# Will this change to a Trainium2 kernel pass its check?

The kernel runs 3 model parts in a row (fnetl, yuan, dsdec) on the 8 cores of one Trainium2 chip. It is written with Tile and Bass and kept as a source tree under src/, which a build step joins into one file. The check builds it, runs it in the instruction-level simulator with the race detector on, and compares the outputs with a reference. The source before the change passes.

## The change

~~~diff
--- a/src/common/plan.py
+++ b/src/common/plan.py
@@ -149,8 +149,8 @@
     "Y2T": ("W8", 0, (128, 8, 24, 2), bf),
     "SG3": ("W9", 0, (128, 6, 24), bf),
     "GT3": ("W2", 0, (128, 2, 6, 24), f32),
-    "FR0": ("B", 0, (128, 8, 192), bf),
-    "FR1": ("B", 3072, (128, 8, 192), bf),
+    "FR0": ("D", 0, (128, 8, 192), bf),
+    "FR1": ("D", 3072, (128, 8, 192), bf),
     "FS0": ("W9", 576, (128, 8, 24), bf),
     "FS1": ("W9", 960, (128, 8, 24), bf),
     "HID3": ("W9", 1344, (128, 6, 24), bf),
--- a/src/dsdec/loads.py
+++ b/src/dsdec/loads.py
@@ -26,6 +26,6 @@
     src = ins["dsdec_w_o"]
     out[4:4] = [Load("WO3", a["WO3"], a["WO3"][:, h, :], src[128 * h : 128 * h + 128, :]) for h in range(2)]
     wd, src = a["WDN"], ins["dsdec_w_down"]
-    out += [Load(f"WD3:{k // 3}", wd, wd[:, k, :], src[128 * k : 128 * k + 128, :]) for k in range(5)]
-    return out + [Load("WD3:1", wd, wd[: HID - 640, 5, :], src[640:HID, :])]
+    out += [Load("WD3", wd, wd[:, k, :], src[128 * k : 128 * k + 128, :]) for k in range(5)]
+    return out + [Load("WD3", wd, wd[: HID - 640, 5, :], src[640:HID, :])]
 
--- a/src/dsdec/stage_attend.py
+++ b/src/dsdec/stage_attend.py
@@ -91,10 +91,13 @@
                 p, lat = prt[:MINE, t, 32 * b : 32 * b + 32], a["LNB"][:MINE, :]
             ins = nc.tensor.matmul(out, p, lat, start=t == 0, stop=t == TILES)
     return pe.tick(ins)
-def run(kit):
+def run(kit, meanwhile):
     nc, a, pe, act, dve = kit.nc, kit.arena, kit.pe, kit.act, kit.dve
     with kit.section("dsdec_attend") as s:
         kit.stream.feed(until="WU3:3", after=(kit.pool, kit.pool.tick(nc.gpsimd.nop())))
+        for part in range(2):
+            kit.pool.tick(nc.gpsimd.memset(a[f"FR{part}"][:], 0.0))
+        s.ends(kit.pool, *a.get("FR0", "FR1"))
         placed = place_queries(kit, (0, 1))
         new_token.latent_row(kit, 5, 6)
         made = new_token.key_column(kit, 7)
@@ -103,16 +106,12 @@
         s.ends(pe, a["GQ"])
         counts = [scores(kit, half) for half in range(2)]
         s.ends(pe, *a.get(*(f"{name}{b}" for name in ("LATT", "ROTT") for b in range(MINE))))
-        pe.hold(nc.gpsimd, counts[1])
-        kit.pool.chain()
-        for part in range(2):
-            kit.pool.tick(nc.gpsimd.memset(a[f"FR{part}"][:], 0.0))
-        s.ends(kit.pool, *a.get("FR0", "FR1"))
         maximum(kit, 0, counts[0])
         turned = new_token.turned(kit, made, 7, 3)
         maximum(kit, 1, counts[1])
         dve.hold(nc.tensor, turned)
         maximum(kit, 2, new_score(kit))
+        meanwhile(s)
         done, fresh, rate = softmax(kit)
         pe.hold(nc.scalar, context(kit, done, fresh))
         dve.hold(nc.scalar)
--- a/src/dsdec/stage_out.py
+++ b/src/dsdec/stage_out.py
@@ -4,7 +4,6 @@
 def run(kit):
     nc, a, pe, act, dve = kit.nc, kit.arena, kit.pe, kit.act, kit.dve
     with kit.section("dsdec_out") as s:
-        kit.stream.feed(until="WD3:0", after=(kit.pool, kit.pool.tick(nc.gpsimd.nop())))
         turned = a.bank(2, 2 * KC * B, dtype=mybir.dt.bfloat16).rearrange("p (h k t) -> p h k t", h=2, k=KC)
         for head in range(2):
             for k in range(KC):
--- a/src/fnetl/stage_ffn.py
+++ b/src/fnetl/stage_ffn.py
@@ -88,7 +88,7 @@
     with kit.section("fnetl_even_up") as s:
         folds = FoldHalves(kit, ("WK", range(KD)))
         up(kit, EVEN, (4, 5, 6, 7), lambda m: folds.steps(2))
-        kit.stream.feed(until="WQ", after=(pe, 3))
+        kit.stream.feed(until="WV", after=(pe, 2))
         nc.scalar.preload_act_table_set(norm.TABLES)
         s.ends_all(pe, act)
         s.last()
--- a/src/schedule.py
+++ b/src/schedule.py
@@ -90,7 +90,7 @@
     stage_queries.run(kit)
     send(scatter_tokens(a["QS"][:], a["GQ"][:]))
     stage_cache.turn(kit, 1, (1, 2, 3, 6, 7))
-    stage_attend.run(kit)
+    stage_attend.run(kit, lambda s: stage_finish.summed(kit, s, 0))
     kit.tc.no_sync_barrier()
     contexts = [scatter_rows(a["CTX"][32 * b : 32 * b + 16, :], a["GC"][8 * b : 8 * b + 8]) for b in range(3)]
     rows = rows_to_root(kit, 1, a["Y1R"][:], lambda rows: rows.rearrange("t (h f) -> (t h) f", h=2))
@@ -98,6 +98,7 @@
     products = [gather(flat(a[f"OS{h}"]), a[f"GO{h}"][:]) for h in range(2)]
     with kit.exchange.over(*(part.dst for part in (*contexts, *products, rows, *sums))):
         send(*contexts)
+        stage_finish.second(kit)
         stage_out.run(kit)
         kit.exchange.start(*products)
         stage_finish.run(kit)
--- a/src/yuan/attend.py
+++ b/src/yuan/attend.py
@@ -83,25 +83,29 @@
         p.raw(j)
     s.ends(pe, *a.get("GZ", "WK", "WQ"))
     p.scale_tables()
-    for j in range(4):
-        p.product(j)
-    folds.steps(KZ)
+    p.product(0)
+    p.product(1)
+    folds.steps(2)
+    p.product(2)
+    folds.steps(2)
+    p.product(3)
     p.turn(0)
     p.turn(1)
     p.turn_leaves(0, act)
     p.turn_leaves(1, act)
     p.rates(4)
     p.turn(2)
+    folds.steps(2)
     p.turn_leaves(2, act)
-    dve.hold(nc.tensor, p.by_block)
-    act.hold(nc.tensor, p.rates_out)
-    dve.hold(nc.tensor, folds.added[-1])
-    p.values(0)
-    p.values_leave(0, act)
+    folds.steps(2)
     act.hold(nc.tensor, p.turned[1][1])
     dve.hold(nc.tensor, p.products[2])
     heads[0].score()
+    dve.hold(nc.tensor, folds.added[-1])
+    act.hold(nc.tensor, p.rates_out)
+    p.values(0)
     heads[0].maxima()
+    p.values_leave(0, act)
     p.turn(3)
     p.turn_leaves(3, dve)
     heads[0].exponentials()
--- a/src/yuan/stage_finish.py
+++ b/src/yuan/stage_finish.py
@@ -2,14 +2,21 @@
 from src.common import fold
 from src.yuan.config import KZ, ROWS
 ADD = mybir.AluOpType.add
+BANKS = (7, 0)
+def summed(kit, s, part):
+    fold.receive(kit, s, f"IN{part}", BANKS[part], first=True)
+def second(kit):
+    with kit.section("yuan_fold") as s:
+        summed(kit, s, 1)
+        s.last()
+        s.ends(kit.pe, kit.arena["CB"])
+        s.ends_all(kit.pe)
 def run(kit):
     nc, a, pe, act, dve = kit.nc, kit.arena, kit.pe, kit.act, kit.dve
     with kit.section("yuan_finish") as s:
-        y, full = a["Y1T"], [fold.receive(kit, s, f"IN{part}", part, first=True) for part in range(2)]
-        kit.stream.feed(until="WD3:1", after=(pe, 2))
+        y = a["Y1T"]
         for part in range(2):
-            bank = a.bank(part, 320).rearrange("p (m t) -> p m t", m=KZ)
-            pe.hold(nc.vector, full[part])
+            bank = a.bank(BANKS[part], 320).rearrange("p (m t) -> p m t", m=KZ)
             n = dve.tick(nc.vector.tensor_tensor(y[:, :, :, part], bank, a["X2"][:, KZ * part : KZ * part + KZ, :], ADD))
         dve.hold(nc.tensor, n)
         rows = a.bank(2, 1024, rows=2 * ROWS, dtype=mybir.dt.bfloat16)
@@ -17,6 +24,7 @@
             both = y[:, j].rearrange("p t h -> p (t h)")
             ins = nc.tensor.transpose(rows[:, 128 * j : 128 * j + 128], both, a["CB"][:, :128])
         pe.hold(nc.scalar, pe.tick(ins))
+        kit.stream.feed(until="WD3", after=(pe, pe.n))
         act.tick(nc.scalar.copy(a["Y1R"][:], rows))
         s.ends(act, a["Y1R"])
         s.last()
~~~

## Review

The change moves FR0 and FR1 from region B to region D, clears them earlier, moves the fold of IN0 into the attend stage in bank 7 and that of IN1 into a new section in bank 0, and alters three stream feeds. This opens src/common/plan.py, lines 81 to 160: which tiles of the last phase share region D with FR0 and FR1?

~~~text
$ cat -n src/common/plan.py | sed -n '81,160p'
81	    "WQ": ("B", 0, (128, 16, 256), bf),
82	    "WK": ("B", 8192, (128, 16, 256), bf),
83	    "WV": ("B", 16384, (128, 16, 256), bf),
84	    "WO": ("B", 24576, (128, 2, 2048), bf),
85	    "WDN": ("C", 0, (128, 6, 2048), bf),
86	    "ZR": ("W12", 0, (128, 8, 40), bf),
87	    "LNZ": ("K", 4960, (128, 80), f32),
88	    "RATEZ": ("W9", 0, (128, 8, 40), f32),
89	    "CRS": ("W1", 0, (128, 2, 320), f32),
90	    "GZ": ("C", 2560, (128, 8, 320), bf),
91	    "GZC": ("C", 7680, (128, 8, 320), bf),
92	    "PTT": ("D", 0, (128, 2, 3, 320), bf),
93	    "V": ("D", 3840, (128, 3, 256), bf),
94	    "P": ("D", 5376, (128, 2, 3, 320), bf),
95	    "QK": ("D", 9216, (128, 4, 320), bf),
96	    "AB0": ("D", 11776, (128, 2, 2, 320), bf),
97	    "AB1": ("W6", 0, (128, 2, 2, 320), bf),
98	    "MIX": ("D", 14336, (128, 2, 320), bf),
99	    "X2": ("W1", 0, (128, 16, 40), f32),
100	    "GT": ("W2", 0, (128, 2, 2, 320), bf),
101	    "RATE": ("W7", 0, (128, 8, 40), f32),
102	    "SQ2": ("W2", 2560, (128, 16, 40), bf),
103	    "H2T0": ("W2", 3840, (128, 8, 40), bf),
104	    "H2T1": ("W2", 4480, (128, 8, 40), bf),
105	    "HID": ("W6", 0, (128, 6, 320), bf),
106	    "SG": ("W9", 0, (128, 2, 320), bf),
107	    "Y1T": ("W8", 0, (128, 8, 40, 2), bf),
108	    "Y1R": ("W11", 0, (80, 1024), bf),
109	    "XM": ("W11", 0, (128, 16, 24), bf),
110	    "P240": ("W7", 0, (128, 8, 24), bf),
111	    "P241": ("W7", 384, (128, 8, 24), bf),
112	    "WG3": ("A", 0, (128, 16, 684), bf),
113	    "WU3": ("A", 21888, (128, 16, 684), bf),
114	    "LATT0": ("B", 0, (128, 4, 1024), bf),
115	    "LATT1": ("B", 8192, (128, 4, 1024), bf),
116	    "LATT2": ("B", 16384, (128, 4, 1024), bf),
117	    "ROTT0": ("B", 24576, (128, 1024), bf),
118	    "ROTT1": ("B", 26624, (128, 1024), bf),
119	    "ROTT2": ("B", 28672, (128, 1024), bf),
120	    "WQ3": ("D", 0, (128, 16, 384), bf),
121	    "WKV": ("W14", 0, (128, 16, 72), bf),
122	    "LAT0": ("F", 0, (128, 8, 512), bf),
123	    "LAT1": ("F", 8192, (128, 8, 512), bf),
124	    "LAT2": ("F", 16384, (128, 8, 512), bf),
125	    "ROT0": ("F", 24576, (128, 8, 64), bf),
126	    "ROT1": ("F", 25600, (128, 8, 64), bf),
127	    "ROT2": ("F", 26624, (128, 8, 64), bf),
128	    "WUK": ("H", 0, (128, 4, 256), bf),
129	    "WUV": ("H", 2048, (128, 4, 256), bf),
130	    "WUKT": ("B", 30720, (128, 2, 512), bf),
131	    "WO3": ("H", 4096, (128, 2, 2048), bf),
132	    "GX0": ("W2", 0, (128, 8, 192), bf),
133	    "GX1": ("W2", 3072, (128, 8, 192), bf),
134	    "X3T": ("W12", 0, (128, 16, 24), bf),
135	    "GO0": ("OUT", 0, (128, 8, 192), bf),
136	    "GO1": ("OUT", 3072, (128, 8, 192), bf),
137	    "SQQ": ("W9", 0, (128, 16, 24), bf),
138	    "HQ0": ("W9", 768, (128, 8, 24), bf),
139	    "HQ1": ("W9", 1152, (128, 8, 24), bf),
140	    "X4": ("W1", 0, (128, 16, 24), f32),
141	    "DR": ("W2", 0, (128, 576), f32),
142	    "SQ3": ("W2", 2560, (128, 16, 24), bf),
143	    "H3T": ("W2", 3840, (128, 16, 24), bf),
144	    "PR": ("W6", 0, (128, 1040), bf),
145	    "PRT": ("W6", 2080, (128, 9, 96), bf),
146	    "CTX": ("W6", 3808, (128, 512), bf),
147	    "OS0": ("W7", 0, (128, 8, 24), bf),
148	    "OS1": ("W7", 384, (128, 8, 24), bf),
149	    "Y2T": ("W8", 0, (128, 8, 24, 2), bf),
150	    "SG3": ("W9", 0, (128, 6, 24), bf),
151	    "GT3": ("W2", 0, (128, 2, 6, 24), f32),
152	    "FR0": ("B", 0, (128, 8, 192), bf),
153	    "FR1": ("B", 3072, (128, 8, 192), bf),
154	    "FS0": ("W9", 576, (128, 8, 24), bf),
155	    "FS1": ("W9", 960, (128, 8, 24), bf),
156	    "HID3": ("W9", 1344, (128, 6, 24), bf),
157	    "Y2R0": ("W11", 0, (48, 512), bf),
158	    "Y2R1": ("W11", 2048, (48, 512), bf),
159	    "QS": ("OUT", 0, (24, 1224), bf),
160	    "GQ": ("OUT", 2464, (24, 1224), bf),
~~~

Line 120 of plan.py places WQ3 at D 0, 16 times 384 two-byte values, so FR0 at D 0 and FR1 at D 3072 both lie inside it. The same plan lines leave open who reads WQ3 and who releases it before the clears of FR0 and FR1. This searches the whole of src/ for WQ3, FR0, FR1 and computed FR names: which stages load, read, clear, send and end these tiles?

~~~text
$ grep -rnE 'WQ3|FR0|FR1|"FR|f"FR|FR\{' src
src/schedule.py:97:    sums = [to_root(flat(a[f"FS{h}"]), a[f"FR{h}"][:], lambda r, h=h: a[f"FR{h}"][:, r, :], own=False) for h in range(2)]
src/common/plan.py:120:    "WQ3": ("D", 0, (128, 16, 384), bf),
src/common/plan.py:152:    "FR0": ("B", 0, (128, 8, 192), bf),
src/common/plan.py:153:    "FR1": ("B", 3072, (128, 8, 192), bf),
src/dsdec/stage_finish.py:12:                got = a[f"FR{part}"][:, r, :] if r else own
src/dsdec/stage_finish.py:29:        s.ends(pe, *a.get("FR0", "FR1", "FS0", "FS1", "CB", "Y2T"))
src/dsdec/stage_attend.py:109:            kit.pool.tick(nc.gpsimd.memset(a[f"FR{part}"][:], 0.0))
src/dsdec/stage_attend.py:110:        s.ends(kit.pool, *a.get("FR0", "FR1"))
src/dsdec/loads.py:21:    out += layout.load(kit, "WQ3", "dsdec_w_q")
src/dsdec/stage_queries.py:30:                w = a["WQ3"][:, HALF * part + k, first : first + count]
src/dsdec/stage_queries.py:61:        s.ends(pe, *a.get("CB", "WQ3", "WKV", "HQ0", "SQQ", "ONES_B"))
src/dsdec/stage_queries.py:106:        s.ends(pe, *a.get("CB", "SQQ", "ONES_B", "HQ1", "WQ3", "WKV", "WUKT", "QB", "M3"))
~~~

The plan lines say nothing of order between stages. This opens src/schedule.py: in which order do the queries, attend, fold, out and finish stages run, and which exchange or barrier stands between them?

~~~text
$ cat -n src/schedule.py | sed -n '40,118p'
40	def fnetl(kit):
41	    a, exchange = kit.arena, kit.exchange
42	    stage_rows.partial(kit)
43	    exchange.send(to_partner(lambda rank: a["PS"][:, 1 - rank % 2], a["PX"][:]))
44	    stage_rows.run(kit)
45	    with exchange.over(*a.get("IN0", "IN1")):
46	        odd, even = halves(kit, "X1B")
47	        exchange.send(odd)
48	        stage_ffn.odd(kit)
49	        exchange.send(even)
50	    with exchange.over(*a.get("SUM0", "GZ", "RATEZ", "SUME")):
51	        exchange.send(scatter(a["OUT0"][:], a["SUM0"][:]))
52	        stage_ffn.even_up(kit)
53	        prepare.turn_angles(kit, (2, 3))
54	        stage_norm.run(kit)
55	        exchange.send(gather(flat(a["ZR"]), a["GZ"][:]), gather(a["LNZ"][:, 40:80], a["RATEZ"][:]))
56	        stage_ffn.even_down(kit)
57	        exchange.send(scatter(a["OUT1"][:], a["SUME"][:]))
58	def yuan(kit):
59	    a, exchange, send = kit.arena, kit.exchange, kit.exchange.send
60	    with exchange.over(*a.get("SUM0", "SUM1", "IN0", "IN1", "RATE")):
61	        sums, inputs = [list(parts) for parts in (scatter_parts(kit), halves(kit, "H2T"))]
62	        stage_attention.run(kit)
63	        exchange.start(sums[0])
64	        exchange.arrive(block=True)
65	        exchange.start(sums[1])
66	        exchange.arrive()
67	        stage_norm.even(kit)
68	        yuan_norm.run(kit, 0)
69	        exchange.start(inputs[0])
70	        stage_norm.even_scaled(kit)
71	        stage_cache.turn(kit, 2, (4, 7, 5, 6))
72	        stage_norm.rows(kit, 0)
73	        yuan_norm.run(kit, 1)
74	        exchange.start(inputs[1])
75	        yuan_norm.rates(kit)
76	        exchange.start(gather(a["LNR"][:, 80:120], a["RATE"][:]))
77	        exchange.arrive(1)
78	        yuan_ffn.first(kit)
79	        exchange.arrive()
80	    send(rows_to_root(kit, 0, a["Y0R"][:80, :], lambda rows: rows))
81	    store(kit, kit.nc.gpsimd, 0)
82	    yuan_ffn.run(kit, dsdec_loads.keys(kit))
83	    last_rows = [gather(flat(a[f"P24{part}"]), a[f"GX{part}"][:]) for part in range(2)]
84	    rows = [scatter(a[f"OUT{part}"][:], a[f"IN{part}"][:]) for part in range(2)]
85	    send(*(x for pair in zip(last_rows, rows) for x in pair))
86	def dsdec(kit):
87	    nc, a, send = kit.nc, kit.arena, kit.exchange.send
88	    stage_cache.run(kit, 0)
89	    stage_queries.first(kit)
90	    stage_queries.run(kit)
91	    send(scatter_tokens(a["QS"][:], a["GQ"][:]))
92	    stage_cache.turn(kit, 1, (1, 2, 3, 6, 7))
93	    stage_attend.run(kit)
94	    kit.tc.no_sync_barrier()
95	    contexts = [scatter_rows(a["CTX"][32 * b : 32 * b + 16, :], a["GC"][8 * b : 8 * b + 8]) for b in range(3)]
96	    rows = rows_to_root(kit, 1, a["Y1R"][:], lambda rows: rows.rearrange("t (h f) -> (t h) f", h=2))
97	    sums = [to_root(flat(a[f"FS{h}"]), a[f"FR{h}"][:], lambda r, h=h: a[f"FR{h}"][:, r, :], own=False) for h in range(2)]
98	    products = [gather(flat(a[f"OS{h}"]), a[f"GO{h}"][:]) for h in range(2)]
99	    with kit.exchange.over(*(part.dst for part in (*contexts, *products, rows, *sums))):
100	        send(*contexts)
101	        stage_out.run(kit)
102	        kit.exchange.start(*products)
103	        stage_finish.run(kit)
104	        send(rows)
105	        store(kit, nc.sync, 1)
106	        dsdec_ffn.run(kit)
107	        send(*sums)
108	    dsdec_finish.run(kit)
109	    out = kit.outs[2][:, :].rearrange("t (h j) -> (t h) j", h=2)
110	    for half, engine in enumerate((nc.scalar, nc.sync)):
111	        engine.dma_start(out[:, 512 * half : 512 * half + 512], a[f"Y2R{half}"][:])
~~~

The diff showed the old wait of gpsimd on counts[1], and the search showed WQ3 ended on the tensor line at stage_queries.py 61 and 106; nothing yet shows how a place changes owner. This opens src/common/section.py: what does ends register, and what does a section hold on entry and exit?

~~~text
$ cat -n src/common/section.py | sed -n '1,45p'
1	class Section:
2	    def __init__(self, kit, name):
3	        self.kit, self.done = kit, {}
4	        self.guard = kit.tc.tile_critical(name=name, done=self.done)
5	    def __enter__(self):
6	        for line in self.kit.lines:
7	            line.n = 0
8	        self.kit.arena.touched.clear()
9	        self.kit.arena.used.clear()
10	        self.kit.stream.enter(self)
11	        self.guard.__enter__()
12	        return self
13	    def ends(self, line, *tensors):
14	        self.at(line.sem, line.n, tensors)
15	    def ends_all(self, *lines):
16	        for line in lines:
17	            self.ends(line, *(self.kit.arena.banks[i] for i in sorted(self.kit.arena.touched)))
18	    def at(self, sem, value, tensors):
19	        self.done.setdefault((sem, value), []).extend(t[:] for t in tensors)
20	    def last(self):
21	        for line in self.kit.lines:
22	            if line.n:
23	                line.chain()
24	                line.tick(line.engine.nop())
25	                self.at(line.sem, line.n, ())
26	    def __exit__(self, *exc):
27	        self.kit.stream.close()
28	        listed = {t.name for tensors in self.done.values() for t in tensors}
29	        missing = {name for name in self.kit.arena.used if self.kit.arena.placed[name].name not in listed}
30	        assert exc[0] or not missing, f"done= leaves out {sorted(missing)}: the section would drain"
31	        for line in self.kit.lines:
32	            assert exc[0] or not line.n or (line.sem, line.n) in self.done, "last() is missing"
33	        return self.guard.__exit__(*exc)
~~~

This opens src/common/arena.py: how is a PSUM bank tracked?

~~~text
$ cat -n src/common/arena.py | sed -n '1,60p'
1	from concourse import mybir
2	from src.common.plan import PLACES, REGIONS
3	BANK = 512
4	SIZE = {mybir.dt.bfloat16: 2, mybir.dt.float32: 4}
5	class Arena:
6	    def __init__(self, nc):
7	        self.nc, self.placed = nc, {}
8	        total = sum(REGIONS.values())
9	        nc.alloc_sbuf_tensor("arena", [128, total], mybir.dt.uint8, align_bytes=64)
10	        base = nc.sbuf_base - total
11	        self.start = {}
12	        for name, size in REGIONS.items():
13	            self.start[name] = base
14	            base += size
15	        self.touched = set()
16	        self.used = set()
17	        self.banks = [nc.alloc_psum_tensor(f"bank{i}", [128, BANK], mybir.dt.float32) for i in range(8)]
18	    def __getitem__(self, name):
19	        self.used.add(name)
20	        if name not in self.placed:
21	            region, offset, shape, dtype = PLACES[name]
22	            size = SIZE[dtype]
23	            for n in shape[1:]:
24	                size *= n
25	            assert offset + size <= REGIONS[region], (name, offset + size, REGIONS[region])
26	            self.placed[name] = self.nc.alloc_sbuf_tensor_at(name, list(shape), dtype, offset=self.start[region] + offset)
27	        return self.placed[name]
28	    def get(self, *names):
29	        return [self[name] for name in names]
30	    def bank(self, i, cols, *, rows=128, at=0, dtype=mybir.dt.float32):
31	        self.touched.add(i)
32	        whole = self.banks[i][:]
33	        return (whole if dtype == mybir.dt.float32 else whole.bitcast(dtype))[:rows, at : at + cols]
~~~

The diff calls fold.receive within the attend section and within a new section. This opens src/common/fold.py: which tile, bank and line does receive use, and what does it end?

~~~text
$ cat -n src/common/fold.py | sed -n '1,60p'
1	from concourse import mybir
2	def part_view(kit, part, blocks):
3	    return kit.arena[f"OUT{part}"][:].rearrange("p s (m t) -> p s m t", m=blocks)
4	def start(kit, bank, residual):
5	    identity = kit.arena["CB"][:, :128] if residual.dtype == mybir.dt.bfloat16 else kit.arena["IDF"][:]
6	    return kit.nc.tensor.matmul(kit.arena.bank(bank, residual.free_size()), identity, residual, start=True, stop=False)
7	def receive(kit, s, place, bank, *, first=False, cols=slice(0, 320), last=True):
8	    nc, a, got = kit.nc, kit.arena, kit.arena[place]
9	    for r in range(8):
10	        out = a.bank(bank, cols.stop - cols.start)
11	        ins = nc.tensor.matmul(out, a["CB"][:, :128], got[:, r, cols], start=first and r == 0, stop=r == 7)
12	    count = kit.pe.tick(ins)
13	    if last:
14	        s.ends(kit.pe, got)
15	    return count
~~~

The diff shows stage_attend.py only around the changed lines. This opens src/dsdec/stage_attend.py from line 80: which banks does run use, and what ends where?

~~~text
$ cat -n src/dsdec/stage_attend.py | sed -n '80,135p'
80	    pe.hold(nc.vector, pe.tick(nc.tensor.transpose(last, a["PD"][:ROWS, :], ident[:ROWS, :ROWS])))
81	    moved.append((dve, dve.tick(nc.vector.tensor_copy(prt[:MINE, TILES, :], last))))
82	    for t in range(TILES + 1):
83	        if t % 4 == 0:
84	            line, count = moved[t // 4]
85	            line.hold(nc.tensor, count)
86	        for b in range(MINE):
87	            out = a.bank(6, 512)[32 * b : 32 * b + 32, :]
88	            if t < TILES:
89	                p, lat = prt[:, t, 32 * b : 32 * b + 32], a[f"LAT{b}"][:, t, :]
90	            else:
91	                p, lat = prt[:MINE, t, 32 * b : 32 * b + 32], a["LNB"][:MINE, :]
92	            ins = nc.tensor.matmul(out, p, lat, start=t == 0, stop=t == TILES)
93	    return pe.tick(ins)
94	def run(kit):
95	    nc, a, pe, act, dve = kit.nc, kit.arena, kit.pe, kit.act, kit.dve
96	    with kit.section("dsdec_attend") as s:
97	        kit.stream.feed(until="WU3:3", after=(kit.pool, kit.pool.tick(nc.gpsimd.nop())))
98	        placed = place_queries(kit, (0, 1))
99	        new_token.latent_row(kit, 5, 6)
100	        made = new_token.key_column(kit, 7)
101	        for line, count in placed:
102	            line.hold(nc.tensor, count)
103	        s.ends(pe, a["GQ"])
104	        counts = [scores(kit, half) for half in range(2)]
105	        s.ends(pe, *a.get(*(f"{name}{b}" for name in ("LATT", "ROTT") for b in range(MINE))))
106	        pe.hold(nc.gpsimd, counts[1])
107	        kit.pool.chain()
108	        for part in range(2):
109	            kit.pool.tick(nc.gpsimd.memset(a[f"FR{part}"][:], 0.0))
110	        s.ends(kit.pool, *a.get("FR0", "FR1"))
111	        maximum(kit, 0, counts[0])
112	        turned = new_token.turned(kit, made, 7, 3)
113	        maximum(kit, 1, counts[1])
114	        dve.hold(nc.tensor, turned)
115	        maximum(kit, 2, new_score(kit))
116	        done, fresh, rate = softmax(kit)
117	        pe.hold(nc.scalar, context(kit, done, fresh))
118	        dve.hold(nc.scalar)
119	        act.tick(nc.scalar.mul(a["CTX"][:ROWS, :], a.bank(6, 512, rows=ROWS), rate))
120	        s.ends(act, a["CTX"])
121	        s.last()
122	        s.ends(pe, *a.get("QP", "CB", "LNB", "M3", "KT", "LNT", "PR", "PD", "PRT", "LAT0", "LAT1", "LAT2"))
123	        s.ends(act, *a.get("QP", "DR", "STAT", "EPS", "PR", "PRT"))
124	        s.ends(dve, *a.get("QP", "KT", "LNB", "GCR", "LNT", "STAT", "PR", "PD", "PRT", "CB"))
125	        s.ends_all(pe, act, dve)
~~~

Fold.py lines 7 to 15 show receive ending only the input tile and not the bank or CB. This opens src/yuan/stage_finish.py: which ends, holds, feeds and last calls stood there before the change?

~~~text
$ cat -n src/yuan/stage_finish.py | sed -n '1,40p'
1	from concourse import mybir
2	from src.common import fold
3	from src.yuan.config import KZ, ROWS
4	ADD = mybir.AluOpType.add
5	def run(kit):
6	    nc, a, pe, act, dve = kit.nc, kit.arena, kit.pe, kit.act, kit.dve
7	    with kit.section("yuan_finish") as s:
8	        y, full = a["Y1T"], [fold.receive(kit, s, f"IN{part}", part, first=True) for part in range(2)]
9	        kit.stream.feed(until="WD3:1", after=(pe, 2))
10	        for part in range(2):
11	            bank = a.bank(part, 320).rearrange("p (m t) -> p m t", m=KZ)
12	            pe.hold(nc.vector, full[part])
13	            n = dve.tick(nc.vector.tensor_tensor(y[:, :, :, part], bank, a["X2"][:, KZ * part : KZ * part + KZ, :], ADD))
14	        dve.hold(nc.tensor, n)
15	        rows = a.bank(2, 1024, rows=2 * ROWS, dtype=mybir.dt.bfloat16)
16	        for j in range(KZ):
17	            both = y[:, j].rearrange("p t h -> p (t h)")
18	            ins = nc.tensor.transpose(rows[:, 128 * j : 128 * j + 128], both, a["CB"][:, :128])
19	        pe.hold(nc.scalar, pe.tick(ins))
20	        act.tick(nc.scalar.copy(a["Y1R"][:], rows))
21	        s.ends(act, a["Y1R"])
22	        s.last()
23	        s.ends(pe, *a.get("Y1T", "CB"))
24	        s.ends(dve, *a.get("Y1T", "X2"))
25	        s.ends_all(pe, act, dve)
~~~

The attend section uses bank 7 through new_token. This opens src/dsdec/new_token.py: which engines write and read banks 5, 6, 7 and 3, and does the wait on turned cover the last read of bank 7?

~~~text
$ cat -n src/dsdec/new_token.py | sed -n '1,80p'
1	from concourse import mybir
2	from src.common.layout import cols
3	from src.dsdec.config import B, DOWN, HEAD_ROW, KC, LATENT, MINE
4	ACTF, ALU, BF = mybir.ActivationFunctionType, mybir.AluOpType, mybir.dt.bfloat16
5	FIRST = 7 * DOWN
6	def latent_row(kit, first_bank, rest_bank):
7	    nc, a, pe, act, dve = kit.nc, kit.arena, kit.pe, kit.act, kit.dve
8	    down = a["GQ"][:, 2 * HEAD_ROW :]
9	    first, rest = a.bank(first_bank, FIRST, rows=MINE), a.bank(rest_bank, DOWN, rows=MINE)
10	    for r in range(8):
11	        out = first[:, DOWN * r : DOWN * r + DOWN] if r < 7 else rest
12	        ins = nc.tensor.matmul(out, a["CB"][:B, r:B:8], down, start=True, stop=True)
13	    pe.hold(nc.scalar, pe.tick(ins))
14	    total, log, rate = a["STAT"][:MINE, 48:50], a["STAT"][:MINE, 50:51], a["STAT"][:MINE, 51:52]
15	    pieces = ((slice(0, FIRST), first), (slice(FIRST, LATENT), rest[:, : LATENT - FIRST]))
16	    for j, (at, piece) in enumerate(pieces):
17	        act.tick(nc.scalar.activation(a["DR"][:MINE, at], piece, ACTF.Square, accum_out=total[:, j : j + 1]))
18	    act.hold(nc.vector)
19	    dve.hold(nc.scalar, dve.tick(nc.vector.tensor_reduce(rate, total, mybir.AxisListType.X, ALU.add)))
20	    act.tick(nc.scalar.activation(log, rate, ACTF.Ln, bias=a["EPS"][:MINE], scale=1.0 / LATENT))
21	    act.chain()
22	    act.hold(nc.vector, act.tick(nc.scalar.activation(rate, log, ACTF.Exp, scale=-0.5)))
23	    for at, piece in pieces:
24	        ins = nc.vector.scalar_tensor_tensor(a["LNB"][:MINE, at], piece, rate, a["GCR"][:, at], ALU.mult, ALU.mult)
25	    return dve.tick(ins)
26	def key_column(kit, bank):
27	    nc, a, pe, dve = kit.nc, kit.arena, kit.pe, kit.dve
28	    out = a.bank(bank, B, rows=64, dtype=BF)
29	    key = a["GQ"][:, 2 * HEAD_ROW + DOWN - 64 :]
30	    pe.hold(nc.vector, pe.tick(nc.tensor.transpose(out, key, a["CB"][:B, :B])))
31	    return dve.tick(nc.vector.tensor_copy(a["KT"][:64, :], out[:, 7:B:8]))
32	def turned(kit, made, turned_bank, key_bank):
33	    nc, a, pe, dve = kit.nc, kit.arena, kit.pe, kit.dve
34	    dve.hold(nc.tensor, made)
35	    out = a.bank(turned_bank, 4 * KC, dtype=BF)
36	    for k in range(KC):
37	        nc.tensor.transpose(out[:, 4 * k : 4 * k + 3], a["LNB"][:MINE, cols(k)], a["CB"][:MINE, :MINE])
38	    key = a.bank(key_bank, MINE, rows=64)
39	    ins = nc.tensor.matmul(key, a["M3"][:64, 0:64], a["KT"][:64, :], start=True, stop=True)
40	    pe.hold(nc.vector, pe.tick(ins))
41	    nc.vector.tensor_copy(a["LNT"][:, 0:KC, :], out.rearrange("p (k b) -> p k b", b=4)[:, :, 0:3])
42	    return dve.tick(nc.vector.tensor_copy(a["LNT"][:64, KC, :], key))
~~~

Hazards: clears in D against WQ3, unchained pool increments, bank 7 overwritten, bank 0 or 7 reused before finish. This opens src/dsdec/stage_out.py: does it write bank 7 or 0 between the folds and their readers?

~~~text
$ cat -n src/dsdec/stage_out.py | sed -n '1,60p'
1	from concourse import mybir
2	from src.common.layout import cols
3	from src.dsdec.config import B, KC, KD
4	def run(kit):
5	    nc, a, pe, act, dve = kit.nc, kit.arena, kit.pe, kit.act, kit.dve
6	    with kit.section("dsdec_out") as s:
7	        kit.stream.feed(until="WD3:0", after=(kit.pool, kit.pool.tick(nc.gpsimd.nop())))
8	        turned = a.bank(2, 2 * KC * B, dtype=mybir.dt.bfloat16).rearrange("p (h k t) -> p h k t", h=2, k=KC)
9	        for head in range(2):
10	            for k in range(KC):
11	                ins = nc.tensor.transpose(turned[:, head, k, :], a["GC"][:, head, cols(k)], a["CB"][:B, :B])
12	        pe.hold(nc.vector, pe.tick(ins))
13	        dve.hold(nc.tensor, dve.tick(nc.vector.tensor_copy(a["GCT"][:], turned)))
14	        mixed = a.bank(0, 2 * B).rearrange("p (h t) -> p h t", h=2)
15	        for head in range(2):
16	            for k in range(KC):
17	                latents = a["GCT"][:, head, k, :].rearrange("p (b r) -> p r b", b=3)
18	                w = a["WUV"][:, k, 128 * head : 128 * head + 128]
19	                ins = nc.tensor.matmul(mixed[:, head, :], w, latents, start=k == 0, stop=k == KC - 1)
20	        pe.hold(nc.vector, pe.tick(ins))
21	        dve.hold(nc.tensor, dve.tick(nc.vector.tensor_copy(a["MX3"][:], mixed)))
22	        for half in range(2):
23	            out = a.bank((1, 3)[half], KD // 2 * B).rearrange("p (m t) -> p m t", m=KD // 2)
24	            for m in range(KD // 2):
25	                for head in range(2):
26	                    w = a["WO3"][:, head, cols(KD // 2 * half + m)]
27	                    ins = nc.tensor.matmul(out[:, m, :], w, a["MX3"][:, head, :], start=head == 0, stop=head == 1)
28	            line, copy = (dve, nc.vector.tensor_copy) if half else (act, nc.scalar.copy)
29	            pe.hold(line.engine, pe.tick(ins))
30	            line.tick(copy(a[f"OS{half}"][:], out))
31	            s.ends(line, a[f"OS{half}"])
32	        s.last()
33	        s.ends(pe, *a.get("CB", "GC", "GCT", "WUV", "WO3", "MX3"))
34	        s.ends(dve, *a.get("GCT", "MX3"))
35	        s.ends_all(pe, act, dve)
~~~

The answer is yes for stage_out.py: line 14 takes bank 0 and line 19 writes it with start, between second and finish. This searches src/ for the sizes, among them B, KC and KZ: how wide is the overwritten part of bank 0?

~~~text
$ grep -rnE '^[A-Z, ]*\b(B|KC|KD|MINE|KZ|T|ROWS)\b.* = ' src
src/common/constants.py:12:ROWS = 0
src/fnetl/config.py:1:T, D, F = 640, 1024, 4096
src/fnetl/config.py:2:ROWS = T // 8
src/fnetl/config.py:3:KD, KT = D // 128, T // 128
src/dsdec/config.py:1:B, D, HEADS, LATENT, TURNED, PAST = 24, 2048, 16, 512, 64, 1024
src/dsdec/config.py:2:MINE = B // 8
src/dsdec/config.py:3:KD = D // 128
src/dsdec/config.py:4:KC = LATENT // 128
src/dsdec/stage_attend.py:6:ROWS = 96
src/yuan/config.py:1:T, D, F, HEADS, E = 320, 2048, 5504, 16, 128
src/yuan/config.py:2:ROWS = T // 8
src/yuan/config.py:3:KD = D // 128
src/yuan/config.py:4:KZ = KD // 2
~~~

The config lines give B 24 and KZ 8. Writing 2 times 24 columns replaces the first 48 of the 320 columns of the IN1 fold in bank 0. The unchained pool increments stay open. Will the run show wrong values?

## Verdict

1. The change folds IN0 into bank 7 in dsdec_attend and IN1 into bank 0 in second, ahead of stage_out.run; stage_finish adds both banks later. Before, folds and additions stood together in yuan_finish.
2. Bank 7: new_token.py lines 40 to 42 copy it on DVE, and run holds PE on turned before the fold. stage_out.py uses banks 2, 0, 1 and 3, so bank 7 survives.
3. Bank 0: stage_out.py lines 14 to 19 write mixed there with start=True. The order between sections is no guard, because it places this write after the fold and before the addition. With B 24, 48 of 320 columns of the IN1 fold are lost. Bank 0 is one fixed tensor in arena.py line 17, so the read is of written memory.
4. FR0 and FR1 overlap WQ3 in D. stage_queries.py lines 61 and 106 end WQ3 on PE, which replaces the hold on counts[1].
5. Open: the pool nop and clears without chain; likely harmless, as the nop comes first.
6. Item 3 weighs most: Y1T part 1 likely comes out wrong.

Forecast: wrong values.

## The check

~~~text
tile_stack_fnetl_yuan_dsdec.py: 39 modules, 2106 lines
Relative error of output 0 in the simulator: 3.311e-03
Relative error of output 1 in the simulator: 1.173e-01
Relative error of output 2 in the simulator: 7.509e-03
E   AssertionError: relative error 1.172670e-01 > 2e-2 in output 1
E   assert 0.11726704428100833 < 0.02
1 failed
~~~

## Finding the cause

The run answers yes: output 1 has relative error 1.173e-01 against 2e-2, while outputs 0 and 2 stay below the limit. In stage_out.py, banks 2, 0, 1 and 3 are taken, and yuan_finish reads 7 and 0 and writes 2. Does a move of mixed from bank 0 to bank 4 restore output 1?

The message names output 1, relative error 1.173e-01 against a limit of 2e-2. BANKS = (7, 0) in src/yuan/stage_finish.py makes second fold IN1 into bank 0, and the added line in src/schedule.py runs second before stage_out.run. Lines 14 to 19 of src/dsdec/stage_out.py, by their numbering before the change, then write mixed into bank 0 with start=True, 2 times 24 columns of 128 rows. Afterwards yuan_finish adds bank 0 to X2 as part 1 of Y1T, so 48 of 320 columns hold head products of dsdec and no IN1 sum. Before the change the fold and the addition stood together in yuan_finish, after stage_out, so bank 0 was free. Outputs 0 and 2 stay within the limit, which agrees with a loss on the path to Y1R.

~~~diff
--- a/src/dsdec/stage_out.py
+++ b/src/dsdec/stage_out.py
@@ -10,7 +10,7 @@
                 ins = nc.tensor.transpose(turned[:, head, k, :], a["GC"][:, head, cols(k)], a["CB"][:B, :B])
         pe.hold(nc.vector, pe.tick(ins))
         dve.hold(nc.tensor, dve.tick(nc.vector.tensor_copy(a["GCT"][:], turned)))
-        mixed = a.bank(0, 2 * B).rearrange("p (h t) -> p h t", h=2)
+        mixed = a.bank(4, 2 * B).rearrange("p (h t) -> p h t", h=2)
         for head in range(2):
             for k in range(KC):
                 latents = a["GCT"][:, head, k, :].rearrange("p (b r) -> p r b", b=3)
~~~

The check likely passes: bank 4 is used neither by the two early folds nor elsewhere in stage_out, and its use in dsdec_attend is ended on PE, ACT and DVE. Output 1 should fall below 2e-2, likely to a few thousandths, with outputs 0 and 2 about unchanged.

~~~text
tile_stack_fnetl_yuan_dsdec.py: 39 modules, 2106 lines
Relative error of output 0 in the simulator: 3.311e-03
Relative error of output 1 in the simulator: 6.543e-03
Relative error of output 2 in the simulator: 7.509e-03
1 passed
~~~

## Why

In the changed kernel, src/yuan/stage_finish.py folds IN1 into PSUM bank 0 in second, which src/schedule.py runs before stage_out.run. There src/dsdec/stage_out.py writes mixed into bank 0 with start=True, covering 2 times 24 of the fold's 320 columns, before yuan_finish adds the bank to X2 for part 1 of Y1T. The check reported relative error 1.173e-01 in output 1, against a limit of 2e-2. Moving mixed alone to bank 4 brought output 1 to 6.543e-03, left the printed errors of outputs 0 and 2 as they were, and passed, which bears the mechanism out.

In the source before the change and in the version that passed, stage_out did not write a bank between the yuan fold into it and the addition that read it; in the failing version it did, in bank 0.

Read before the verdict: src/common/plan.py:81-160, src/schedule.py:40-118, src/common/section.py:1-45, src/common/arena.py:1-60, src/common/fold.py:1-60, src/dsdec/stage_attend.py:80-135, src/yuan/stage_finish.py:1-40, src/dsdec/new_token.py:1-80, src/dsdec/stage_out.py:1-60.
